# Will this change to a Trainium2 kernel pass its check?

The kernel runs 3 model parts in a row (pe, gru, lumina) on the 8 cores of one Trainium2 chip. It is written with Tile and Bass and kept as a source tree under src/, which a build step joins into one file. The check builds it, runs it in the instruction-level simulator with the race detector on, and compares the outputs with a reference. The source before the change passes.

## The change

~~~diff
--- a/src/pe/attention.py
+++ b/src/pe/attention.py
@@ -21,7 +21,7 @@
     if n == 0:
         s.ht.wait(nc.tensor, 10)
     if n == 1:
-        s.t1.wait(nc.tensor, max(count(turns, "dve", "kq", m) for m in (1, 2)))
+        s.t1.wait(nc.tensor, max(count(turns, "dve", "kq", m) for m in (2, 4)))
     q = slice(BLOCKS[b], BLOCKS[b] + Q)
     for kt in range(2):
         j = 2 * (n % PER) + kt
@@ -40,7 +40,7 @@
     if n % PER == 0:
         s.nd.wait(nc.tensor, 2 * b - 2)
     if n in (0, PER):
-        s.nk.wait(nc.tensor, count(turns, "dve", "XY", 4 if n == 0 else 1))
+        s.nk.wait(nc.tensor, count(turns, "dve", "XY", 6 if n == 0 else 3))
     s.vv.wait(nc.tensor, min(n + 1, 5))
     for kt in range(2):
         j = 2 * (n % PER) + kt
--- a/src/pe/config.py
+++ b/src/pe/config.py
@@ -6,5 +6,5 @@
 FIRST = 512
 G, E = 96, 64
 STEPS, SEQ = 6, 16
-GROUPS = {"K": ((0, 256), (256, 512), (768, 512)), "Q": ((0, 512), (512, 256), (768, 512))}
+GROUPS = {"K": ((0, 256), (256, 512), (768, 256), (1024, 256)), "Q": ((0, 256), (256, 512), (768, 512))}
 
--- a/src/pe/front.py
+++ b/src/pe/front.py
@@ -7,19 +7,20 @@
 def names(op, *numbers):
     return " ".join(f"{op}{n}" for n in numbers)
 LAST = attention.PER * len(attention.BLOCKS)
-PE = """H6 M H14 T0 H7 T1 H6 T2 B K0 T3 T4 x0 V0 Q0 T5 c0 c1 T6 c2 c3 K1 T7 T8 c4 c5 y0 T9 x1 k0 q0 V1 K2 k1 V2 x2 k2
-        s0 V3 s1 s2 w0 V4 s3 w1 Q1 s4 w2 s5 w3 y1 s6 w4 Q2a q1 s7 w5 Q2b s8 w6 s9 w7 y2 s10 w8 s11 w9 q2
-        """ + " ".join(f"s{n + 2} w{n}" for n in range(10, LAST - 2)) + f" w{LAST - 2} w{LAST - 1}"
-ACT = "T0 T1 W T2 B K0 T3 T4 V0 Q0 T5 c0 c1 T6 c2 c3 K1 T7 T8 c4 c5 T9 V1 K2 V2 e0 V3 e1 e2 V4 e3 Q1 e4 e5 e6 e7 Q2 " + names("e", *range(8, LAST))
-DVE = """S0 G0 N0 S1 G1 S2 N1 G2 A W N2 S3 G3 S4 N3 G4 S5 N4 G5 x0 S6 N5 G6 X0 S7 N6 G7 S8 N7 G8 S9 N8 G9 y0 N9
-         x1 Y0 X1 k0 q0 x2 X2 Z0 k1 k2 y1 Y1 Z1 q1 d0 y2 Y2 Z2 q2 d1 d2 d3 d4"""
-POOL = "R0 R1 R2 R3 R4 D0 R5 D1 R6 D2 R7 D3 R8 R9 D4 D5"
+PE = """H14 T0 H3 c0 c1 H3 T1 H3 c2 H3 T2 B K0 T3 Q0 c3 c4 c5 T4 x0 V0 T5 V1 T6 K1 T7 T8 y0 K2 T9 x1 k0 q0
+        x2 K3 V2a x3 V2b k1 k2 k3 s0 Q1a V3a s1 s2 w0 Q1b s3 w1 V3b y1 q1 s4 w2 V4 w3 s5 w4 s6 w5 Q2a s7 s8 w6 Q2b
+        s9 w7 s10 w8 y2 s11 w9 s12 w10 q2 s13 w11
+        """ + " ".join(f"s{n + 2} w{n}" for n in range(12, LAST - 2)) + f" w{LAST - 2} w{LAST - 1}"
+ACT = "T0 c0 c1 T1 c2 W T2 B K0 T3 Q0 c3 c4 c5 T4 V0 T5 V1 T6 K1 T7 T8 K2 T9 K3 V2 e0 e1 e2 Q1 e3 V3 e4 V4 e5 e6 e7 Q2 " + names("e", *range(8, LAST))
+DVE = """S0 G0 N0 S1 G1 S2 N1 G2 A W N2 S3 G3 S4 N3 G4 x0 S5 N4 G5 X0 S6 N5 G6 S7 N6 G7 S8 N7 G8 S9 N8 G9 y0 N9
+         x1 Y0 x2 X1 k0 x3 X2 q0 X3 Z0 k1 k2 k3 y1 q1 Y1 Z1 f0 d0 f1 y2 f2 Y2 Z2 q2 f3 d1 f4 f5 d2 f6 f7 d3 d4"""
+POOL = "R0 D0 D1 R1 D2 R2 D3 D4 R3 D5 R4 R5 R6 R7 R8 R9"
 TURNS = Turns(pe=PE, act=ACT, dve=DVE)
 UNIT = {"K": 0, "Q": 1, "k": 0, "q": 1, "x": 0, "y": 1, "X": 0, "Y": 1}
 def section(tc, a, t, k, ins, stream):
     nc, tk = tc.nc, {}
     s = Sems(tc, "pf", own="ws fg fin", pe="bm tr ct pj rt nr pv st2 po fl qt", act="be ht cs qb vv ex ln qs",
-             dve="vec st ag hr t1 qc ro sq nk kb bd cl fm rc nd", pool="ve rs wo cd bz")
+             dve="vec st ag hr t1 qc ro sq nk kb bd cl fm rc nd wo", pool="ve rs cd bz")
     def pe(order):
         for op, i, part in steps(order):
             m = 2 * i + UNIT.get(op, 0)
@@ -36,7 +37,7 @@
             elif op == "c":
                 qkv.table_block(nc, a, t, k, s, i)
             elif op == "V":
-                qkv.values(nc, a, t, s, TURNS, i)
+                qkv.values(nc, a, t, s, i, part)
             elif op in "KQ":
                 qkv.project(nc, a, t, s, TURNS, m, part)
             elif op in "sw":
@@ -80,6 +81,8 @@
                 qkv.bound(nc, t, s, TURNS, i)
             elif op == "d":
                 attention.divide(nc, a, t, k, s, i)
+            elif op == "f":
+                proj.fold_scale(nc, t, s, stream, tk, i)
             else:
                 qkv.combine(nc, a, t, s, TURNS, m)
     def pool(order):
@@ -94,22 +97,24 @@
     with tc.tile_critical(name="pe_front", done=done):
         tk.update(l_load.cond(nc, t, ins, stream))
         tk.update(load.first(nc, t, ins, stream))
+        load.tables(nc, t, ins, stream, tk, nc.gpsimd, 0)
+        pe("H6 M")
+        mod.silu(nc, a, t, s)
+        nc.scalar.preload_act_table_set("natural_log_exp_and_others")
+        load.tables(nc, t, ins, stream, tk, nc.scalar, 1)
         tk.update(load.second(nc, t, s, ins, stream, tk))
         tk.update(l_load.modulation(nc, t, ins, stream))
         tk.update(load.rows(nc, t, ins, stream))
         s.bz.up(nc.gpsimd.memset(t["bvrow"][:, :], 0.0))
         pool(POOL)
         pe(PE)
-        mod.silu(nc, a, t, s)
-        nc.scalar.preload_act_table_set("natural_log_exp_and_others")
         act(ACT)
         dve(DVE)
         attention.report(nc, a, t, s)
         s.vv.wait(nc.sync, 5)
-        s.ro.wait(nc.sync, 6)
+        s.ro.wait(nc.sync, 7)
         tk["w_mod"].append(l_load.w_mod(nc, t, ins, stream, 2))
         tk["w_down"] = load.down(nc, t, ins, stream, 1)
-        proj.fold_scale(nc, t, s, stream, tk, qkv.count(TURNS, "dve", "kq", 4))
         close(nc, a, s, done, "dve act pe pool", [(s.fg, ["flag", "send"])])
     return tk
 
--- a/src/pe/ln_a.py
+++ b/src/pe/ln_a.py
@@ -13,17 +13,17 @@
     b_a, one = t["gb_a"][:, 1, :], t["ones"][0:1, 0:1]
     for m in range(2):
         for ch in range(c.K):
-            pe.matmul(a.bank(5, 1, at=m), lhsT=t["wraw"][:, m, ch, :], rhs=b_a[:, ch : ch + 1], start=ch == 0, stop=False)
-        pe.matmul(a.bank(5, 1, at=m), lhsT=t["braw"][:, m, :], rhs=one, start=False, stop=True)
-    row = a.bank(5, 128, rows=slice(0, 1), at=64)
+            pe.matmul(a.bank(6, 1, at=m), lhsT=t["wraw"][:, m, ch, :], rhs=b_a[:, ch : ch + 1], start=ch == 0, stop=False)
+        pe.matmul(a.bank(6, 1, at=m), lhsT=t["braw"][:, m, :], rhs=one, start=False, stop=True)
+    row = a.bank(6, 128, rows=slice(0, 1), at=64)
     for ch in range(c.K):
         pe.matmul(row, lhsT=b_a[:, ch : ch + 1], rhs=t["wraw"][:, 2, ch, :], start=ch == 0, stop=False)
     s.bm.up(pe.matmul(row, lhsT=one, rhs=t["braw"][:, 2, :], start=False, stop=True))
 def store_biases(nc, a, t, s):
     s.bm.wait(nc.scalar, 1)
     s.bz.wait(nc.scalar, 1)
-    nc.scalar.copy(t["beff"][:, 0:2], a.bank(5, 2))
-    s.be.up(nc.scalar.copy(t["bvrow"][0:1, :], a.bank(5, 128, rows=slice(0, 1), at=64)))
+    nc.scalar.copy(t["beff"][:, 0:2], a.bank(6, 2))
+    s.be.up(nc.scalar.copy(t["bvrow"][0:1, :], a.bank(6, 128, rows=slice(0, 1), at=64)))
 def scale_weights(nc, t, s, stream, tk, eng, chunks):
     s.vec.wait(eng, 1)
     for ticket in tk["w"]:
--- a/src/pe/load.py
+++ b/src/pe/load.py
@@ -13,8 +13,6 @@
         if i in weights:
             m, name = weights[i]
             k["w"].append(stream.load(sp, t["wraw"][:, m, :, :], ins[name].rearrange("(p j) n -> p j n", j=8)))
-        if i in (4, 5):
-            k["cs"] += rope.load(stream, sp, ins[("pe_cos", "pe_sin")[i - 4]], t["csrow"], i - 4, ((0, 4), (512, 4), (1024, 2)))
     k["gb"] = [stream.load(act, t["gb_a"][:, j, :], ins[name].rearrange("(p j) -> p j", j=8)) for j, name in enumerate(("pe_g_a", "pe_b_a"))]
     k["b"] = [stream.load(act, t["braw"][:, j, :], ins[name][:].partition_broadcast(1)) for j, name in enumerate(("pe_b_q", "pe_b_k", "pe_b_v"))]
     return k
@@ -24,6 +22,8 @@
         nc.sync.dma_start(out=t["xo_g"][16 * s : 16 * s + 16, :], in_=g[s, bass.ds(pid * 16, 16), :])
     for n in range(2):
         nc.sync.dma_start(out=t["xo_e"][64 * n : 64 * n + 64, :], in_=ins["pe_x"][bass.ds(pid * 64, 64), 512 * n : 512 * n + 512])
+def tables(nc, t, ins, stream, tk, queue, j):
+    tk["cs"] += rope.load(stream, queue, ins[("pe_cos", "pe_sin")[j]], t["csrow"], j, ((0, 4), (512, 4), (1024, 2)))
 def second(nc, t, s, ins, stream, tk):
     k = {}
     for ticket in tk["w"] + tk["cs"] + tk["gb"] + tk["b"]:
--- a/src/pe/proj.py
+++ b/src/pe/proj.py
@@ -7,12 +7,10 @@
     return t["bc_" + own][0 : OWN[own], i + 1 if own == "g" else i, :]
 def place(a, own, n=0):
     return a.bank(n, rows=slice(0, 96)) if own == "g" else a.bank(2)
-def fold_scale(nc, t, s, stream, tk, ready):
-    s.ro.wait(nc.gpsimd, ready)
-    stream.need(nc.gpsimd, tk["ls_a"])
-    for ch in range(c.K):
-        stream.need(nc.gpsimd, tk["w_o"][ch // 4])
-        s.wo.up(nc.gpsimd.tensor_tensor(out=t["w_o"][:, ch, :], in0=t["w_o"][:, ch, :], in1=t["bc_g"][:, 0, :], op=ALU.mult))
+def fold_scale(nc, t, s, stream, tk, ch):
+    stream.need(nc.vector, tk["ls_a"])
+    stream.need(nc.vector, tk["w_o"][ch // 4])
+    s.wo.up(nc.vector.tensor_tensor(out=t["w_o"][:, ch, :], in0=t["w_o"][:, ch, :], in1=t["bc_g"][:, 0, :], op=ALU.mult))
 def prepare(nc, t, s, stream, tk):
     for ticket in (tk["b_o"], tk["ls_a"]):
         stream.need(nc.vector, ticket)
--- a/src/pe/qkv.py
+++ b/src/pe/qkv.py
@@ -5,8 +5,11 @@
 ALU = mybir.AluOpType
 AX = mybir.AxisListType
 OPS = ("KQ", "kq", "xy", "XY")
-BANK = (2, 3, 2, 6, 2, 7)
-TURN_BANK = (4, 5, 4, 6, 7, 7)
+BANK = (2, 3, 2, 3, 7, 6, 2)
+TURN_BANK = (4, 5, 4, 7, 5, 6, 7)
+BEFORE = {2: ("XY", 0), 3: ("XY", 1), 6: ("XY", 2)}
+TURN_BEFORE = {2: ("kq", 0), 4: ("kq", 1), 6: ("XY", 4), 3: ("kq", 6), 5: ("XY", 5)}
+V_BANK = 6
 def unit(m):
     name = "Q" if m % 2 else "K"
     return (0 if m % 2 else 1), *c.GROUPS[name][m // 2], name
@@ -35,13 +38,16 @@
     s.ct.wait(nc.scalar, x + 1)
     out = t[("cosT", "sinT")[j]][:, at : at + 128 * w].rearrange("q (p n) -> q p n", n=w)
     s.cs.up(nc.scalar.copy(out, a.bank_bf(4 + x % 2, 128 * w).rearrange("q (n p) -> q p n", n=w)))
+def freed(nc, s, turns, by):
+    if by:
+        ops, m = by
+        (s.nk if ops == "XY" else s.t1).wait(nc.tensor, count(turns, "dve", ops, m))
 def project(nc, a, t, s, turns, m, part=""):
     col, at, n, _ = unit(m)
     s.ws.wait(nc.tensor, 8)
     s.ht.wait(nc.tensor, (at + n) // 128)
-    if m in (2, 4):
-        s.nk.wait(nc.tensor, count(turns, "dve", "XY", m - 2))
-    s.vv.wait(nc.tensor, {3: 5, 5: 4}.get(m, 0))
+    freed(nc, s, turns, BEFORE.get(m))
+    s.vv.wait(nc.tensor, 5 if m == 5 else 0)
     for ch in range(4 if part == "b" else 0, 4 if part == "a" else c.K):
         last = nc.tensor.matmul(a.bank(BANK[m], n), lhsT=t["wqkv"][:, col, ch, :], rhs=t["hT"][:, ch, at : at + n], start=ch == 0, stop=ch == c.K - 1, skip_group_check=True)
     if part != "a":
@@ -55,12 +61,7 @@
     col, at, n, _ = unit(m)
     s.qb.wait(nc.tensor, count(turns, "act", "KQ", m))
     s.cs.wait(nc.tensor, 6)
-    if m == 2:
-        s.t1.wait(nc.tensor, count(turns, "dve", "kq", 0))
-    elif m == 4:
-        s.vv.wait(nc.tensor, 2)
-    elif m in (3, 5):
-        s.nk.wait(nc.tensor, count(turns, "dve", "XY", m))
+    freed(nc, s, turns, TURN_BEFORE.get(m))
     s.rt.up(nc.tensor.matmul(a.bank(TURN_BANK[m], n), lhsT=k.rot, rhs=t["qk0"][:, col, at : at + n], start=True, stop=True, skip_group_check=True))
 def combine(nc, a, t, s, turns, m):
     col, at, n, name = unit(m)
@@ -74,7 +75,7 @@
     s.qc.wait(nc.vector, turn)
     s.ro.up(nc.vector.tensor_tensor(out=t[name][:, cols], in0=q, in1=tmp, op=ALU.add))
 MARGIN = 1 + 1 / 64
-K_ALL, Q_UNITS, OTHER, BIAS, LARGER = 3, 4, 8, 11, 14
+K_ALL, Q_UNITS, OTHER, BIAS, LARGER = 4, 5, 8, 11, 14
 def square(nc, t, s, turns, m):
     col, at, n, _ = unit(m)
     q = t["qk0"][:, col, at : at + n]
@@ -97,28 +98,27 @@
     first = K_ALL if u == 0 else Q_UNITS + u
     n = Q_UNITS + u + 1 - first
     if u == 0:
-        s.nk.wait(v, max(count(turns, "dve", "XY", m) for m in (0, 2, 4)))
-        step(v.tensor_reduce(out=x[:, K_ALL : K_ALL + 1], in_=x[:, 0:3], axis=AX.X, op=ALU.max))
+        s.nk.wait(v, max(count(turns, "dve", "XY", m) for m in (0, 2, 4, 6)))
+        step(v.tensor_reduce(out=x[:, K_ALL : K_ALL + 1], in_=x[:, 0:K_ALL], axis=AX.X, op=ALU.max))
     for h in range(2):
         last = v.tensor_copy(x[64 * h : 64 * h + 64, OTHER : OTHER + n], x[64 - 64 * h : 128 - 64 * h, first : first + n])
     step(last)
     step(v.tensor_tensor(out=x[:, LARGER + 2 - n : LARGER + 2], in0=x[:, first : first + n], in1=x[:, OTHER : OTHER + n], op=ALU.max))
     s.bd.up(v.tensor_scalar(x[:, BIAS + u : BIAS + u + 1], x[:, LARGER + 1 : LARGER + 2], x[:, LARGER : LARGER + 1], -c.SCALE * c.HEAD / 2 * MARGIN, ALU.add, ALU.mult))
-def values(nc, a, t, s, turns, v):
-    if v == 3:
-        s.t1.wait(nc.tensor, count(turns, "dve", "kq", 4))
+def values(nc, a, t, s, v, part=""):
     s.ws.wait(nc.tensor, 8)
     s.ht.wait(nc.tensor, 2 * v + 2)
     s.be.wait(nc.tensor, 1)
-    s.vv.wait(nc.tensor, v - 1)
-    for i in range(2):
-        ps = a.bank(6 + v % 2, 128, at=128 * i)
+    s.vv.wait(nc.tensor, v)
+    for i in {"": (0, 1), "a": (0,), "b": (1,)}[part]:
+        ps = a.bank(V_BANK, 128, at=128 * i)
         for ch in range(c.K):
             nc.tensor.matmul(ps, lhsT=t["hT"][:, ch, 128 * (2 * v + i) : 128 * (2 * v + i) + 128], rhs=t["wqkv"][:, 2, ch, :], start=ch == 0, stop=False)
         last = nc.tensor.matmul(ps, lhsT=t["ones"][:, :], rhs=t["bvrow"][:, :], start=False, stop=True)
-    s.pv.up(last)
+    if part != "a":
+        s.pv.up(last)
 def store_values(nc, a, t, s, v):
     s.pv.wait(nc.scalar, v + 1)
     out = t["V"][:, 2 * v : 2 * v + 2, :].rearrange("p n (x d) -> p n x d", x=3)[:, :, 0::2, :]
-    s.vv.up(nc.scalar.copy(out, a.bank(6 + v % 2, 256).rearrange("p (n x d) -> p n x d", n=2, x=2)))
+    s.vv.up(nc.scalar.copy(out, a.bank(V_BANK, 256).rearrange("p (n x d) -> p n x d", n=2, x=2)))
 
~~~

## Review

The diff rewrites the order strings PE, ACT, DVE and POOL in src/pe/front.py and moves the cosine and sine table loads from load.first to load.tables. This read is to show how section turns each order letter into instructions before the change.

~~~text
$ cat -n src/pe/front.py | sed -n '1,80p'
1	from src.common.sems import Sems, close
2	from src.common.turns import Turns, steps
3	from src.common.warm import warm
4	from src.lumina import load as l_load
5	from src.lumina import mod
6	from src.pe import attention, attention_true_max, ln_a, load, proj, qkv
7	def names(op, *numbers):
8	    return " ".join(f"{op}{n}" for n in numbers)
9	LAST = attention.PER * len(attention.BLOCKS)
10	PE = """H6 M H14 T0 H7 T1 H6 T2 B K0 T3 T4 x0 V0 Q0 T5 c0 c1 T6 c2 c3 K1 T7 T8 c4 c5 y0 T9 x1 k0 q0 V1 K2 k1 V2 x2 k2
11	        s0 V3 s1 s2 w0 V4 s3 w1 Q1 s4 w2 s5 w3 y1 s6 w4 Q2a q1 s7 w5 Q2b s8 w6 s9 w7 y2 s10 w8 s11 w9 q2
12	        """ + " ".join(f"s{n + 2} w{n}" for n in range(10, LAST - 2)) + f" w{LAST - 2} w{LAST - 1}"
13	ACT = "T0 T1 W T2 B K0 T3 T4 V0 Q0 T5 c0 c1 T6 c2 c3 K1 T7 T8 c4 c5 T9 V1 K2 V2 e0 V3 e1 e2 V4 e3 Q1 e4 e5 e6 e7 Q2 " + names("e", *range(8, LAST))
14	DVE = """S0 G0 N0 S1 G1 S2 N1 G2 A W N2 S3 G3 S4 N3 G4 S5 N4 G5 x0 S6 N5 G6 X0 S7 N6 G7 S8 N7 G8 S9 N8 G9 y0 N9
15	         x1 Y0 X1 k0 q0 x2 X2 Z0 k1 k2 y1 Y1 Z1 q1 d0 y2 Y2 Z2 q2 d1 d2 d3 d4"""
16	POOL = "R0 R1 R2 R3 R4 D0 R5 D1 R6 D2 R7 D3 R8 R9 D4 D5"
17	TURNS = Turns(pe=PE, act=ACT, dve=DVE)
18	UNIT = {"K": 0, "Q": 1, "k": 0, "q": 1, "x": 0, "y": 1, "X": 0, "Y": 1}
19	def section(tc, a, t, k, ins, stream):
20	    nc, tk = tc.nc, {}
21	    s = Sems(tc, "pf", own="ws fg fin", pe="bm tr ct pj rt nr pv st2 po fl qt", act="be ht cs qb vv ex ln qs",
22	             dve="vec st ag hr t1 qc ro sq nk kb bd cl fm rc nd", pool="ve rs wo cd bz")
23	    def pe(order):
24	        for op, i, part in steps(order):
25	            m = 2 * i + UNIT.get(op, 0)
26	            if op == "M":
27	                mod.turn_cond(nc, a, t, k, s, stream, tk)
28	            elif op == "T":
29	                ln_a.transpose(nc, a, t, k, s, i)
30	            elif op == "B":
31	                ln_a.biases(nc, a, t, s, stream, tk)
32	            elif op == "H":
33	                warm(nc, a, t, i, 7)
34	            elif op in "xy":
35	                qkv.norms(nc, a, t, k, s, TURNS, m)
36	            elif op == "c":
37	                qkv.table_block(nc, a, t, k, s, i)
38	            elif op == "V":
39	                qkv.values(nc, a, t, s, TURNS, i)
40	            elif op in "KQ":
41	                qkv.project(nc, a, t, s, TURNS, m, part)
42	            elif op in "sw":
43	                (attention.scores if op == "s" else attention.weigh)(nc, a, t, s, TURNS, i)
44	            else:
45	                qkv.rotate(nc, a, t, k, s, TURNS, m)
46	    def act(order):
47	        for op, i, _ in steps(order):
48	            if op == "W":
49	                ln_a.scale_weights(nc, t, s, stream, tk, nc.scalar, range(4))
50	            elif op == "T":
51	                ln_a.evacuate(nc, a, t, s, i)
52	            elif op == "B":
53	                ln_a.store_biases(nc, a, t, s)
54	            elif op == "c":
55	                qkv.store_block(nc, a, t, s, i)
56	            elif op == "V":
57	                qkv.store_values(nc, a, t, s, i)
58	            elif op == "e":
59	                attention.exponentials(nc, a, t, s, i)
60	            else:
61	                qkv.add_bias(nc, a, t, s, TURNS, 2 * i + UNIT[op])
62	    def dve(order):
63	        for op, i, _ in steps(order):
64	            m = 2 * i + UNIT.get(op, 0)
65	            if op == "S":
66	                ln_a.stats(nc, t, s, stream, tk, i)
67	            elif op == "G":
68	                ln_a.aggregate(nc, t, s, i)
69	            elif op == "N":
70	                ln_a.normalize(nc, t, s, i)
71	            elif op == "A":
72	                ln_a.gain(nc, t, s, stream, tk)
73	            elif op == "W":
74	                ln_a.scale_weights(nc, t, s, stream, tk, nc.vector, range(4, 8))
75	            elif op in "xy":
76	                qkv.square(nc, t, s, TURNS, m)
77	            elif op in "XY":
78	                qkv.maximum(nc, a, t, s, TURNS, m)
79	            elif op == "Z":
80	                qkv.bound(nc, t, s, TURNS, i)
~~~

The lines mapped these letters: c is qkv.table_block, V qkv.values, K and Q qkv.project, x and y qkv.norms, X and Y qkv.maximum, Z qkv.bound; the waits lie in src/pe/qkv.py. That file, also in the diff, is read from its head: which banks and semaphores do table_block, project, rotate and combine use?

~~~text
$ cat -n src/pe/qkv.py | sed -n '1,80p'
1	from concourse import mybir
2	from src.common import rope
3	from src.pe import config as c
4	AF = mybir.ActivationFunctionType
5	ALU = mybir.AluOpType
6	AX = mybir.AxisListType
7	OPS = ("KQ", "kq", "xy", "XY")
8	BANK = (2, 3, 2, 6, 2, 7)
9	TURN_BANK = (4, 5, 4, 6, 7, 7)
10	def unit(m):
11	    name = "Q" if m % 2 else "K"
12	    return (0 if m % 2 else 1), *c.GROUPS[name][m // 2], name
13	def group(name, row):
14	    return 2 * max(g for g, (at, _) in enumerate(c.GROUPS[name]) if at <= row) + (name == "Q")
15	def count(turns, engine, ops, m):
16	    return turns(engine, ops, ops[m % 2], m // 2)
17	def duplicate(nc, t, s, stream, tk, x):
18	    stream.need(nc.gpsimd, tk["cs"][x])
19	    j, _, w, tile = block(x)
20	    for h in range(2):
21	        last = rope.duplicate(nc, t["csrow"], t["csdup"], slice(tile, tile + w), j, h)
22	    s.cd.up(last)
23	def block(x):
24	    return x // 3, *((0, 4, 0), (512, 4, 4), (1024, 2, 8))[x % 3]
25	def table_block(nc, a, t, k, s, x):
26	    j, at, w, tile = block(x)
27	    s.cd.wait(nc.tensor, x + 1)
28	    s.cs.wait(nc.tensor, x - 1)
29	    s.be.wait(nc.tensor, 1)
30	    for n in range(w):
31	        last = nc.tensor.transpose(a.bank_bf(4 + x % 2, 128, at=128 * n), t["csdup"][:, j, tile + n, :], k.ident)
32	    s.ct.up(last)
33	def store_block(nc, a, t, s, x):
34	    j, at, w, _ = block(x)
35	    s.ct.wait(nc.scalar, x + 1)
36	    out = t[("cosT", "sinT")[j]][:, at : at + 128 * w].rearrange("q (p n) -> q p n", n=w)
37	    s.cs.up(nc.scalar.copy(out, a.bank_bf(4 + x % 2, 128 * w).rearrange("q (n p) -> q p n", n=w)))
38	def project(nc, a, t, s, turns, m, part=""):
39	    col, at, n, _ = unit(m)
40	    s.ws.wait(nc.tensor, 8)
41	    s.ht.wait(nc.tensor, (at + n) // 128)
42	    if m in (2, 4):
43	        s.nk.wait(nc.tensor, count(turns, "dve", "XY", m - 2))
44	    s.vv.wait(nc.tensor, {3: 5, 5: 4}.get(m, 0))
45	    for ch in range(4 if part == "b" else 0, 4 if part == "a" else c.K):
46	        last = nc.tensor.matmul(a.bank(BANK[m], n), lhsT=t["wqkv"][:, col, ch, :], rhs=t["hT"][:, ch, at : at + n], start=ch == 0, stop=ch == c.K - 1, skip_group_check=True)
47	    if part != "a":
48	        s.pj.up(last)
49	def add_bias(nc, a, t, s, turns, m):
50	    col, at, n, _ = unit(m)
51	    s.be.wait(nc.scalar, 1)
52	    s.pj.wait(nc.scalar, count(turns, "pe", "KQ", m))
53	    s.qb.up(nc.scalar.activation(t["qk0"][:, col, at : at + n], a.bank(BANK[m], n), AF.Identity, bias=t["beff"][:, col : col + 1]))
54	def rotate(nc, a, t, k, s, turns, m):
55	    col, at, n, _ = unit(m)
56	    s.qb.wait(nc.tensor, count(turns, "act", "KQ", m))
57	    s.cs.wait(nc.tensor, 6)
58	    if m == 2:
59	        s.t1.wait(nc.tensor, count(turns, "dve", "kq", 0))
60	    elif m == 4:
61	        s.vv.wait(nc.tensor, 2)
62	    elif m in (3, 5):
63	        s.nk.wait(nc.tensor, count(turns, "dve", "XY", m))
64	    s.rt.up(nc.tensor.matmul(a.bank(TURN_BANK[m], n), lhsT=k.rot, rhs=t["qk0"][:, col, at : at + n], start=True, stop=True, skip_group_check=True))
65	def combine(nc, a, t, s, turns, m):
66	    col, at, n, name = unit(m)
67	    cols, turn = slice(at, at + n), count(turns, "dve", "kq", m)
68	    q, tmp = t["qk0"][:, col, cols], t["rope_tmp"][:, turn % 2, 0:n]
69	    s.cs.wait(nc.vector, 6)
70	    s.ro.wait(nc.vector, turn - 2)
71	    s.rt.wait(nc.vector, count(turns, "pe", "kq", m))
72	    s.t1.up(nc.vector.tensor_tensor(out=tmp, in0=a.bank(TURN_BANK[m], n), in1=t["sinT"][:, cols], op=ALU.mult))
73	    s.qc.up(nc.vector.tensor_tensor(out=q, in0=q, in1=t["cosT"][:, cols], op=ALU.mult))
74	    s.qc.wait(nc.vector, turn)
75	    s.ro.up(nc.vector.tensor_tensor(out=t[name][:, cols], in0=q, in1=tmp, op=ALU.add))
76	MARGIN = 1 + 1 / 64
77	K_ALL, Q_UNITS, OTHER, BIAS, LARGER = 3, 4, 8, 11, 14
78	def square(nc, t, s, turns, m):
79	    col, at, n, _ = unit(m)
80	    q = t["qk0"][:, col, at : at + n]
~~~

The lines gave table_block banks 4 and 5, and line 29 makes the tensor queue wait for be 1, a line the diff leaves in place. New PE puts c0 and c1 ahead of B; hazards: this be wait, moved banks, renumbered nk, t1 and vv counts, new table queues. Which lines in src raise or await be or bm?

~~~text
$ grep -rnE '\b(be|bm)\.(up|wait)|\bbe\b|\bbm\b' src
src/pe/front.py:21:    s = Sems(tc, "pf", own="ws fg fin", pe="bm tr ct pj rt nr pv st2 po fl qt", act="be ht cs qb vv ex ln qs",
src/pe/ln_a.py:21:    s.bm.up(pe.matmul(row, lhsT=one, rhs=t["braw"][:, 2, :], start=False, stop=True))
src/pe/ln_a.py:23:    s.bm.wait(nc.scalar, 1)
src/pe/ln_a.py:26:    s.be.up(nc.scalar.copy(t["bvrow"][0:1, :], a.bank(5, 128, rows=slice(0, 1), at=64)))
src/pe/qkv.py:29:    s.be.wait(nc.tensor, 1)
src/pe/qkv.py:51:    s.be.wait(nc.scalar, 1)
src/pe/qkv.py:112:    s.be.wait(nc.tensor, 1)
~~~

The one raise of be is ln_a.py line 26 in store_biases, behind the bm wait of line 23; bm is raised at line 21 in biases, which is PE letter B. The import of Sems in front.py names src.common.sems. How do Sems, up and wait behave, and can a wait be dropped?

~~~text
$ grep -rnE . src/common/sems.py
1:ENGINES = {"pe": "tensor", "act": "scalar", "dve": "vector", "pool": "gpsimd"}
2:class Sem:
3:    def __init__(self, tc, name):
4:        self.sem = tc.alloc_semaphore(name)
5:        self.n = self.base = 0
6:        self.seen = {}
7:    def rebase(self):
8:        self.base = self.n
9:        return self
10:    def count(self):
11:        return self.n - self.base
12:    def up(self, inst, by=1):
13:        inst.then_inc(self.sem, by)
14:        self.n += by
15:        return self.count()
16:    def wait(self, engine, value):
17:        key = str(engine.engine)
18:        value += self.base
19:        if value > self.base and value > self.seen.get(key, 0):
20:            engine.wait_ge(self.sem, value)
21:            self.seen[key] = value
22:class Sems:
23:    banks = {}
24:    @classmethod
25:    def start(cls):
26:        cls.banks.clear()
27:    def __init__(self, tc, section, own="", **by_engine):
28:        for name in own.split():
29:            setattr(self, name, Sem(tc, f"{section}_{name}"))
30:        for engine, names in by_engine.items():
31:            bank = self.banks.setdefault(engine, [])
32:            for i, name in enumerate(names.split()):
33:                if i == len(bank):
34:                    bank.append(Sem(tc, f"{engine}_{i}"))
35:                assert not hasattr(self, name), name
36:                setattr(self, name, bank[i].rebase())
37:def close(nc, a, s, done, engines, early=(), dram=(), most=None, late=()):
38:    named = [n for _, names in early for n in names]
39:    for sem, names in early:
40:        done[(sem.sem, sem.n)] = a.whole(*names)
(45 lines in all)
~~~

Alongside the semaphore file, the import in front.py names src.common.turns as the source of steps and Turns. The read is to answer whether steps yields the letters of an order string in the order written, and whether Turns reorders or checks them in any way.

~~~text
$ cat -n src/common/turns.py | sed -n '1,50p'
1	def steps(program):
2	    for step in program.split():
3	        part = step[-1] if step[-1] in "ab" and len(step) > 1 else ""
4	        yield step[0], int(step[1 : len(step) - len(part)] or 0), part
5	class Turns:
6	    def __init__(self, **programs):
7	        self.programs = {e: list(steps(p)) for e, p in programs.items()}
8	    def __call__(self, engine, ops, op, number):
9	        n = 0
10	        for o, i, part in self.programs[engine]:
11	            if o in ops and part != "a":
12	                n += 1
13	                if (o, i) == (op, number):
14	                    return n
15	        raise KeyError((engine, op, number))
~~~

Sem.wait issues a real wait whenever its value exceeds the base and the engine has not already seen it, so be 1 stays for c0; steps yields letters in written order. Left to settle: the emission order in section. Does the tile_critical block build PE and ACT once, in string order?

~~~text
$ cat -n src/pe/front.py | sed -n '80,120p'
80	                qkv.bound(nc, t, s, TURNS, i)
81	            elif op == "d":
82	                attention.divide(nc, a, t, k, s, i)
83	            else:
84	                qkv.combine(nc, a, t, s, TURNS, m)
85	    def pool(order):
86	        for op, i, _ in steps(order):
87	            if op == "R":
88	                ln_a.rstd(nc, t, k, s, i)
89	            else:
90	                qkv.duplicate(nc, t, s, stream, tk, i)
91	    done = {}
92	    a.used.clear()
93	    attention_true_max.expect_to_skip(tc)
94	    with tc.tile_critical(name="pe_front", done=done):
95	        tk.update(l_load.cond(nc, t, ins, stream))
96	        tk.update(load.first(nc, t, ins, stream))
97	        tk.update(load.second(nc, t, s, ins, stream, tk))
98	        tk.update(l_load.modulation(nc, t, ins, stream))
99	        tk.update(load.rows(nc, t, ins, stream))
100	        s.bz.up(nc.gpsimd.memset(t["bvrow"][:, :], 0.0))
101	        pool(POOL)
102	        pe(PE)
103	        mod.silu(nc, a, t, s)
104	        nc.scalar.preload_act_table_set("natural_log_exp_and_others")
105	        act(ACT)
106	        dve(DVE)
107	        attention.report(nc, a, t, s)
108	        s.vv.wait(nc.sync, 5)
109	        s.ro.wait(nc.sync, 6)
110	        tk["w_mod"].append(l_load.w_mod(nc, t, ins, stream, 2))
111	        tk["w_down"] = load.down(nc, t, ins, stream, 1)
112	        proj.fold_scale(nc, t, s, stream, tk, qkv.count(TURNS, "dve", "kq", 4))
113	        close(nc, a, s, done, "dve act pe pool", [(s.fg, ["flag", "send"])])
114	    return tk
~~~

Together with the block in front.py, src/pe/load.py is named by the diff as the place where tables now appends to tk cs. This read is to show whether first creates cs, where ls_a and w_o enter tk, and what the two queues carry.

~~~text
$ cat -n src/pe/load.py | sed -n '1,60p'
1	from concourse import bass
2	from src.common import rope
3	from src.pe import config as c
4	VECS = (("pe_g_m", 0, 8), ("pe_b_m", 8, 8), ("pe_b_up", 16, 32))
5	BC = ("pe_ls_a", "pe_ls_m", "pe_b_down")
6	def first(nc, t, ins, stream):
7	    k = {"w": [], "cs": []}
8	    sp, act = nc.sync, nc.scalar
9	    x = ins["pe_x"].rearrange("(n p) d -> p n d", p=128)
10	    weights = {1: (1, "pe_w_k"), 2: (0, "pe_w_q"), 3: (2, "pe_w_v")}
11	    for i in range(c.TILES):
12	        k["x", i] = stream.load(sp, t["x"][:, i, :], x[:, i, :])
13	        if i in weights:
14	            m, name = weights[i]
15	            k["w"].append(stream.load(sp, t["wraw"][:, m, :, :], ins[name].rearrange("(p j) n -> p j n", j=8)))
16	        if i in (4, 5):
17	            k["cs"] += rope.load(stream, sp, ins[("pe_cos", "pe_sin")[i - 4]], t["csrow"], i - 4, ((0, 4), (512, 4), (1024, 2)))
18	    k["gb"] = [stream.load(act, t["gb_a"][:, j, :], ins[name].rearrange("(p j) -> p j", j=8)) for j, name in enumerate(("pe_g_a", "pe_b_a"))]
19	    k["b"] = [stream.load(act, t["braw"][:, j, :], ins[name][:].partition_broadcast(1)) for j, name in enumerate(("pe_b_q", "pe_b_k", "pe_b_v"))]
20	    return k
21	def own_rows(nc, t, ins, pid):
22	    g = ins["pe_x"][c.FIRST :, :].rearrange("(t s) d -> t s d", t=c.STEPS)
23	    for s in range(c.STEPS):
24	        nc.sync.dma_start(out=t["xo_g"][16 * s : 16 * s + 16, :], in_=g[s, bass.ds(pid * 16, 16), :])
25	    for n in range(2):
26	        nc.sync.dma_start(out=t["xo_e"][64 * n : 64 * n + 64, :], in_=ins["pe_x"][bass.ds(pid * 64, 64), 512 * n : 512 * n + 512])
27	def second(nc, t, s, ins, stream, tk):
28	    k = {}
29	    for ticket in tk["w"] + tk["cs"] + tk["gb"] + tk["b"]:
30	        stream.need(nc.sync, ticket)
31	    k["vec"] = [stream.load(nc.sync, t["vrow"][row : row + n, :], ins[name].rearrange("(c p) -> c p", p=128)) for name, row, n in VECS]
32	    k["ls_a"] = row(nc, t, ins, stream, 0)
33	    w_o, w_up = (ins[n].rearrange("(c p) n -> p c n", p=128) for n in ("pe_w_o", "pe_w_up"))
34	    k["w_o"] = [stream.load(nc.sync, t["w_o"][:, 4 * m : 4 * m + 4, :], w_o[:, 4 * m : 4 * m + 4, :]) for m in range(2)]
35	    for half in range(2):
36	        k["w_up", half] = [stream.load(nc.sync, t[f"w_up{half}"][:, 2 * m : 2 * m + 2, :], w_up[:, 2 * m : 2 * m + 2, 2048 * half : 2048 * half + 2048]) for m in range(4)]
37	    k["b_o"] = stream.load(nc.sync, t["b_o"][:, :], ins["pe_b_o"][:].partition_broadcast(1))
38	    s.hr.wait(nc.sync, c.TILES)
39	    return k
40	def row(nc, t, ins, stream, j):
41	    return stream.load(nc.sync, t["bc_g"][:, j, :], ins[BC[j]][:].partition_broadcast(128))
42	def rows(nc, t, ins, stream):
43	    k = {"bc": [row(nc, t, ins, stream, j) for j in (1, 2)], "bc_e": []}
44	    for n in range(2):
45	        for ticket in k["bc"]:
46	            stream.need(nc.sync, ticket)
47	        k["bc_e"].append(stream.load(nc.sync, t["bc_e"][64 * n : 64 * n + 64, :, :], t["bc_g"][64 * n : 64 * n + 64, 1:3, 512 * n : 512 * n + 512]))
48	    return k
49	def down(nc, t, ins, stream, part):
50	    w = ins["pe_w_down"].rearrange("(c p) n -> p c n", p=128)
51	    return [stream.load(nc.sync, t["w_down"][:, 4 * m : 4 * m + 4, :], w[:, 4 * m : 4 * m + 4, :]) for m in range(4 * part, 4 * part + 4)]
~~~

The grep put the raise of bm and be in src/pe/ln_a.py. This read is to show what biases and store_biases wait for, and whether transpose or evacuate, which stand beside c0 on the tensor and scalar queues, take any part in raising be.

~~~text
$ cat -n src/pe/ln_a.py | sed -n '1,80p'
1	from concourse import mybir
2	from src.common import norm
3	from src.pe import config as c
4	AF = mybir.ActivationFunctionType
5	ALU = mybir.AluOpType
6	def gain(nc, t, s, stream, tk):
7	    stream.need(nc.vector, tk["gb"][0])
8	    s.vec.up(nc.vector.tensor_copy(t["gain"][:, :], t["gb_a"][:, 0, :]))
9	def biases(nc, a, t, s, stream, tk):
10	    pe = nc.tensor
11	    for ticket in [tk["gb"][1]] + tk["w"] + tk["b"]:
12	        stream.need(pe, ticket)
13	    b_a, one = t["gb_a"][:, 1, :], t["ones"][0:1, 0:1]
14	    for m in range(2):
15	        for ch in range(c.K):
16	            pe.matmul(a.bank(5, 1, at=m), lhsT=t["wraw"][:, m, ch, :], rhs=b_a[:, ch : ch + 1], start=ch == 0, stop=False)
17	        pe.matmul(a.bank(5, 1, at=m), lhsT=t["braw"][:, m, :], rhs=one, start=False, stop=True)
18	    row = a.bank(5, 128, rows=slice(0, 1), at=64)
19	    for ch in range(c.K):
20	        pe.matmul(row, lhsT=b_a[:, ch : ch + 1], rhs=t["wraw"][:, 2, ch, :], start=ch == 0, stop=False)
21	    s.bm.up(pe.matmul(row, lhsT=one, rhs=t["braw"][:, 2, :], start=False, stop=True))
22	def store_biases(nc, a, t, s):
23	    s.bm.wait(nc.scalar, 1)
24	    s.bz.wait(nc.scalar, 1)
25	    nc.scalar.copy(t["beff"][:, 0:2], a.bank(5, 2))
26	    s.be.up(nc.scalar.copy(t["bvrow"][0:1, :], a.bank(5, 128, rows=slice(0, 1), at=64)))
27	def scale_weights(nc, t, s, stream, tk, eng, chunks):
28	    s.vec.wait(eng, 1)
29	    for ticket in tk["w"]:
30	        stream.need(eng, ticket)
31	    for ch in chunks:
32	        out, w, g = t["wqkv"][:, :, ch, :], t["wraw"][:, :, ch, :], t["gain"][:, ch : ch + 1]
33	        if eng is nc.scalar:
34	            s.ws.up(eng.activation(out, w, AF.Copy, scale=g))
35	        else:
36	            s.ws.up(eng.tensor_scalar(out, w, g, None, ALU.mult))
37	def stats(nc, t, s, stream, tk, i):
38	    stream.need(nc.vector, tk["x", i])
39	    raw = t["raw"][:, i % 2, :]
40	    for j in range(2):
41	        s.st.up(nc.vector.bn_stats(out=raw[:, 6 * j : 6 * j + 6], in_=t["x"][:, i, 512 * j : 512 * j + 512]))
42	def aggregate(nc, t, s, i):
43	    s.st.wait(nc.vector, 2 * i + 2)
44	    s.ag.up(nc.vector.bn_aggr(out=t["mv"][:, i, :], in_=t["raw"][:, i % 2, :]))
45	def rstd(nc, t, k, s, i):
46	    s.ag.wait(nc.gpsimd, i + 1)
47	    s.rs.up(norm.rstd(nc, t["mv"][:, i, 1:2], t["rs"][:, i : i + 1], k.mhalf[:, 0:1], c.EPS, s.ve))
48	def normalize(nc, t, s, i):
49	    s.rs.wait(nc.vector, i + 1)
50	    s.tr.wait(nc.vector, i - 2)
51	    s.hr.up(norm.normalize(nc, t[f"hrow{i % 3}"][:, :], t["x"][:, i, :], t["mv"][:, i, 0:1], t["rs"][:, i : i + 1]))
52	def transpose(nc, a, t, k, s, i):
53	    s.hr.wait(nc.tensor, i + 1)
54	    s.ht.wait(nc.tensor, i - 1)
55	    ps, h = a.bank_bf(i % 2), t[f"hrow{i % 3}"]
56	    for ch in range(c.K):
57	        last = nc.tensor.transpose(ps[:, 128 * ch : 128 * ch + 128], h[:, ch :: c.K], k.ident)
58	    s.tr.up(last)
59	def evacuate(nc, a, t, s, i):
60	    s.tr.wait(nc.scalar, i + 1)
61	    ps = a.bank_bf(i % 2).rearrange("p (c r) -> p c r", c=c.K)
62	    s.ht.up(nc.scalar.copy(t["hT"][:, :, 128 * i : 128 * i + 128], ps))
~~~

The block emits each of PE and ACT once; with the change H6 and M are emitted ahead of PE, and silu, the preload of the activation table and the table loads ahead of load.second. first creates cs, second adds ls_a and w_o before use; bm rises in biases alone, while transpose and evacuate raise tr and ht. Still open: does Tile keep each engine's order inside tile_critical?

~~~text
$ grep -rnE 'tile_critical|critical section|[Dd]eadlock|program order' docs
(library or docs, not printed)
~~~

The same diff also moves the projections, rotations and values to new banks, so their waits need the other half of src/pe/qkv.py. This read is to show which bank norms uses, what maximum and square wait for and raise, and how the old values call guarded banks 6 and 7.

~~~text
$ cat -n src/pe/qkv.py | sed -n '76,126p'
76	MARGIN = 1 + 1 / 64
77	K_ALL, Q_UNITS, OTHER, BIAS, LARGER = 3, 4, 8, 11, 14
78	def square(nc, t, s, turns, m):
79	    col, at, n, _ = unit(m)
80	    q = t["qk0"][:, col, at : at + n]
81	    s.qb.wait(nc.vector, count(turns, "act", "KQ", m))
82	    if m > 1:
83	        s.nr.wait(nc.vector, count(turns, "pe", "xy", m - 2))
84	    s.sq.up(nc.vector.tensor_tensor(out=t[f"sq{m % 2}"][:, 0:n], in0=q, in1=q, op=ALU.mult))
85	def norms(nc, a, t, k, s, turns, m):
86	    n = unit(m)[2]
87	    s.sq.wait(nc.tensor, count(turns, "dve", "xy", m))
88	    s.nr.up(nc.tensor.matmul(a.bank(BANK[m], n), lhsT=k.head_mean, rhs=t[f"sq{m % 2}"][:, 0:n], start=True, stop=True, skip_group_check=True))
89	def maximum(nc, a, t, s, turns, m):
90	    n, at = unit(m)[2], (Q_UNITS if m % 2 else 0) + m // 2
91	    s.nr.wait(nc.vector, count(turns, "pe", "xy", m))
92	    s.nk.up(nc.vector.tensor_reduce(out=t["ksm"][:, at : at + 1], in_=a.bank(BANK[m], n), axis=AX.X, op=ALU.max))
93	def bound(nc, t, s, turns, u):
94	    v, x = nc.vector, t["ksm"]
95	    s.nk.wait(v, count(turns, "dve", "XY", 2 * u + 1))
96	    step = lambda inst: s.kb.wait(v, s.kb.up(inst))
97	    first = K_ALL if u == 0 else Q_UNITS + u
98	    n = Q_UNITS + u + 1 - first
99	    if u == 0:
100	        s.nk.wait(v, max(count(turns, "dve", "XY", m) for m in (0, 2, 4)))
101	        step(v.tensor_reduce(out=x[:, K_ALL : K_ALL + 1], in_=x[:, 0:3], axis=AX.X, op=ALU.max))
102	    for h in range(2):
103	        last = v.tensor_copy(x[64 * h : 64 * h + 64, OTHER : OTHER + n], x[64 - 64 * h : 128 - 64 * h, first : first + n])
104	    step(last)
105	    step(v.tensor_tensor(out=x[:, LARGER + 2 - n : LARGER + 2], in0=x[:, first : first + n], in1=x[:, OTHER : OTHER + n], op=ALU.max))
106	    s.bd.up(v.tensor_scalar(x[:, BIAS + u : BIAS + u + 1], x[:, LARGER + 1 : LARGER + 2], x[:, LARGER : LARGER + 1], -c.SCALE * c.HEAD / 2 * MARGIN, ALU.add, ALU.mult))
107	def values(nc, a, t, s, turns, v):
108	    if v == 3:
109	        s.t1.wait(nc.tensor, count(turns, "dve", "kq", 4))
110	    s.ws.wait(nc.tensor, 8)
111	    s.ht.wait(nc.tensor, 2 * v + 2)
112	    s.be.wait(nc.tensor, 1)
113	    s.vv.wait(nc.tensor, v - 1)
114	    for i in range(2):
115	        ps = a.bank(6 + v % 2, 128, at=128 * i)
116	        for ch in range(c.K):
117	            nc.tensor.matmul(ps, lhsT=t["hT"][:, ch, 128 * (2 * v + i) : 128 * (2 * v + i) + 128], rhs=t["wqkv"][:, 2, ch, :], start=ch == 0, stop=False)
118	        last = nc.tensor.matmul(ps, lhsT=t["ones"][:, :], rhs=t["bvrow"][:, :], start=False, stop=True)
119	    s.pv.up(last)
120	def store_values(nc, a, t, s, v):
121	    s.pv.wait(nc.scalar, v + 1)
122	    out = t["V"][:, 2 * v : 2 * v + 2, :].rearrange("p n (x d) -> p n x d", x=3)[:, :, 0::2, :]
123	    s.vv.up(nc.scalar.copy(out, a.bank(6 + v % 2, 256).rearrange("p (n x d) -> p n x d", n=2, x=2)))
~~~

The diff renumbers the t1 and nk counts in src/pe/attention.py for score 1 and for weigh 0 and PER. This read is to show which banks scores and weigh write and which waits stand before them, so that the shared banks 2 to 7 can be weighed.

~~~text
$ cat -n src/pe/attention.py | sed -n '1,75p'
1	from concourse import mybir
2	from src.common import attend
3	from src.common.warm import warm
4	from src.pe import config as c
5	from src.pe.qkv import BIAS, count, group
6	AF = mybir.ActivationFunctionType
7	ALU = mybir.AluOpType
8	AX = mybir.AxisListType
9	BLOCKS = (0, 256, 512, 768, 1024)
10	Q, PER = 256, 5
11	FLOOR, UNSAFE = 2.0**-60, 2.0**-58
12	def head(h):
13	    return slice(64 * h, 64 * h + 64)
14	def pair_of(n):
15	    return (0, 4)[n % 2]
16	def scores(nc, a, t, s, turns, n):
17	    b = n // PER
18	    units = (group("Q", BLOCKS[b]), group("K", 256 * (n % PER)))
19	    s.ex.wait(nc.tensor, n - 1)
20	    s.ro.wait(nc.tensor, max(count(turns, "dve", "kq", m) for m in units))
21	    if n == 0:
22	        s.ht.wait(nc.tensor, 10)
23	    if n == 1:
24	        s.t1.wait(nc.tensor, max(count(turns, "dve", "kq", m) for m in (1, 2)))
25	    q = slice(BLOCKS[b], BLOCKS[b] + Q)
26	    for kt in range(2):
27	        j = 2 * (n % PER) + kt
28	        for h in range(2):
29	            last = nc.tensor.matmul(a.bank(pair_of(n) + h, Q, at=Q * kt), lhsT=t["K"][head(h), 128 * j : 128 * j + 128], rhs=t["Q"][head(h), q], start=True, stop=True, skip_group_check=True)
30	    s.st2.up(last)
31	def exponentials(nc, a, t, s, n):
32	    u = group("Q", BLOCKS[n // PER]) // 2
33	    s.bd.wait(nc.scalar, u + 1)
34	    s.st2.wait(nc.scalar, n + 1)
35	    s.po.wait(nc.scalar, n - 2)
36	    s.ex.up(nc.scalar.activation(t["PT"][:, n % 3, :], a.bank(pair_of(n), 1024), AF.Exp, bias=t["ksm"][:, BIAS + u : BIAS + u + 1], scale=c.SCALE))
37	def weigh(nc, a, t, s, turns, n):
38	    b = n // PER
39	    s.ex.wait(nc.tensor, n + 1)
40	    if n % PER == 0:
41	        s.nd.wait(nc.tensor, 2 * b - 2)
42	    if n in (0, PER):
43	        s.nk.wait(nc.tensor, count(turns, "dve", "XY", 4 if n == 0 else 1))
44	    s.vv.wait(nc.tensor, min(n + 1, 5))
45	    for kt in range(2):
46	        j = 2 * (n % PER) + kt
47	        for h in range(2):
48	            last = nc.tensor.matmul(a.bank(2 + b % 2, Q, at=Q * h), lhsT=t["V"][:, j, 64 * h : 64 * h + 128], rhs=t["PT"][:, n % 3, 512 * h + Q * kt : 512 * h + Q * kt + Q],
49	                                    start=j == 0 and h == 0, stop=j == c.TILES - 1, skip_group_check=True)
50	    s.po.up(last)
51	def slots(t, b, h):
52	    at = BLOCKS[b]
53	    if at < c.FIRST:
54	        return t["send"][head(h), at // 64 : at // 64 + 4, c.G :], lambda x: x.rearrange("p (r i) -> p r i", r=4)
55	    step = (at - c.FIRST) // 128
56	    out = t["send"][head(h), :, 0 : c.G].rearrange("p r (t i) -> p t r i", t=6)[:, step : step + 2, :, :]
57	    return out, lambda x: x.rearrange("p (t r i) -> p t r i", t=2, r=8)
58	def divide(nc, a, t, k, s, b):
59	    v, bank, last = nc.vector, 2 + b % 2, b + 1 == len(BLOCKS)
60	    s.po.wait(v, PER * b + PER)
61	    cl, rc = t["cl"][:, b % 2, :], t["rc"][:, b % 2, :]
62	    for h in range(2):
63	        s.cl.up(v.tensor_scalar(cl[head(h)], a.bank(bank, Q, rows=head(1 - h), at=Q * h), FLOOR, None, ALU.max))
64	    s.cl.wait(v, 2 * b + 2)
65	    s.fm.up(v.tensor_reduce(out=t["fm"][:, b : b + 1], in_=cl, axis=AX.X, op=ALU.min))
66	    if last:
67	        s.cl.wait(nc.scalar, 2 * b + 2)
68	        s.rc.wait(nc.scalar, b - 1)
69	        s.nd.wait(nc.scalar, 2 * b - 2)
70	        s.ln.wait(nc.scalar, s.ln.up(attend.log_sums(nc, cl, rc)))
71	        s.ln.up(attend.inverse(nc, rc))
72	        cross_minimum(nc, a, t, k, s)
73	        s.ln.wait(v, 2)
74	    else:
75	        s.rc.up(v.reciprocal(rc, cl))
~~~

The docs grep pointed to docs/trainium-docs/programming-models/02-tile.md, line 118, where a section body is raw Bass, in which Tile puts no wait from one of the body's instructions to another; norms uses BANK, values 6 and 7, weigh 2 and 3. Read there next: does that passage leave each engine's traced order fixed, so that c0 cannot move behind B?

~~~text
$ cat -n docs/trainium-docs/programming-models/02-tile.md | sed -n '114,165p'
(library or docs, not printed)
~~~

The passage says that a section body is raw Bass, so one body instruction gets no wait on another from Tile; nothing in the lines lets c0 move behind B. The be wait does not come out. The run is to answer: does the changed kernel stop with engines waiting on each other?

## Verdict

1. The change moves c0 and c1 ahead of B in PE and in ACT, and moves the biases from bank 5 to bank 6. It leaves qkv.py line 29 in table_block: the tensor queue waits for be 1.
2. Before, B stood ahead of c0 in both strings.
3. Now the tensor queue reaches c0 behind T0 and waits for be 1. The grep over src shows one raise of be, ln_a.py line 26, in store_biases on the scalar queue; it follows a wait for bm (line 23), raised at line 21 by PE's B, which stands behind c0.
4. The scalar queue also stops first at its own c0, waiting for ct 1 (qkv.py line 35), raised by table_block at line 32. Both queues stand still. Sem.wait (sems.py lines 16-21) issues this wait, and steps keeps the written order.
5. Banks: K1, Q1 and K3 wait for nk of X0, Y0 and X1; k1, k2, k3, q1 and q2 have TURN_BEFORE waits; V waits for be and the previous vv in bank 6, Q2 for vv 5; scores 1 waits for k2 in bank 5, weigh 0 and 5 for X3 and Y1. The PE, ACT and DVE orders of K/Q, k/q and x/y agree. No bank hazard was found.
6. The internals of the table loads in rope.load stay unread and open, but weigh less than the cycle.

Forecast: deadlock.

## The check

~~~text
tile_stack_pe_gru_lumina.py: 50 modules, 2193 lines
E   concourse.bass_interp.DeadlockException: Deadlock detected!
Core 5 deadlocked waiting for Sem116 (act_0), sem=0 is_ge 1 in I-473
Core 5 deadlocked waiting for Sem107 (pe_2), sem=0 is_ge 1 in I-1063
Core 5 deadlocked waiting for Sem119 (act_3), sem=0 is_ge 1 in I-1249
Core 5 deadlocked waiting for Sem126 (dve_2), sem=5 is_ge 6 in I-426
Core 5 deadlocked waiting for Sem127 (dve_3), sem=4 is_ge 10 in I-366
(cores stuck: [0, 1, 2, 3, 4, 5, 6, 7]; every core's waits and its program are in check.log)
1 failed
~~~

## Finding the cause

The output answers yes: act_0 stays at 0 of 1 on the tensor queue, with pe_2 and act_3 also stuck. Before line 29 of table_block is cured, whatever else its be wait covered matters: turn_cond runs on PE ahead of c0. Which banks does src give to turn_cond and silu?

~~~text
$ grep -rnE 'bank(_bf)?\(' src
src/pe/proj.py:9:    return a.bank(n, rows=slice(0, 96)) if own == "g" else a.bank(2)
src/pe/proj.py:28:                pe.matmul(a.bank(2, rows=slice(64 * f, 64 * f + 64)), lhsT=t["ones"][0:1, 0:64], rhs=t["lb_o"][:, 512 * f : 512 * f + 512], start=False, stop=False, skip_group_check=True)
src/pe/proj.py:35:                last = nc.tensor.matmul(a.bank(2, rows=slice(64 * f, 64 * f + 64)), lhsT=t["recv"][:, ch, c.G :], rhs=t["w_o"][:, ch, 512 * f : 512 * f + 512], start=False, stop=ch == 7, skip_group_check=True)
src/pe/mlp.py:17:    ps = a.bank(UP_BANKS[m % 4], 160)
src/pe/mlp.py:23:    s.ge.up(nc.scalar.activation(t["hid"][:, m, :], a.bank(UP_BANKS[m % 4], 160), AF.Gelu_apprx_tanh, bias=t["vec"][:, 16 + m : 17 + m]))
src/pe/mlp.py:28:        last = nc.tensor.matmul(a.bank(2 + n, rows=slice(0, 96)), lhsT=t["hid"][:, m, 0:96], rhs=t["w_down"][:, m, 512 * n : 512 * n + 512], start=i == 0, stop=i == M - 1)
src/pe/mlp.py:32:        last = nc.tensor.matmul(a.bank(6, rows=slice(64 * n, 64 * n + 64)), lhsT=t["hid"][:, i, 96:160], rhs=t["w_down"][:, i, 512 * n : 512 * n + 512], start=i == 0, stop=i == M - 1)
src/pe/mlp.py:40:    s.fy.up(nc.vector.tensor_tensor(out=tmp, in0=a.bank(2 + n if own == "g" else 6, rows=rows), in1=bc(t, own, "ls_m")[:, cols], op=ALU.mult))
src/pe/attention_true_max.py:20:                ps = a.bank(h, w)
src/pe/attention_true_max.py:26:            ps = a.bank_bf(4 + h, 128, rows=row)
src/pe/attention_true_max.py:37:                nc.tensor.matmul(a.bank(pair + h, Q, at=Q * kt), lhsT=t["K"][head(h), 128 * j : 128 * j + 128], rhs=t["Q"][head(h), q], start=True, stop=False)
src/pe/attention_true_max.py:38:                nc.tensor.matmul(a.bank(pair + h, Q, at=Q * kt), lhsT=t["ones"][row, :], rhs=t["nmT"][row, :], start=False, stop=True)
src/pe/attention_true_max.py:40:        nc.scalar.activation(p, a.bank(pair, 1024), AF.Exp, scale=c.SCALE)
src/pe/attention_true_max.py:44:                nc.tensor.matmul(a.bank(bank, Q, at=Q * h), lhsT=t["V"][:, j, 64 * h : 64 * h + 128], rhs=p[:, 512 * h + Q * kt : 512 * h + Q * kt + Q],
src/pe/attention_true_max.py:48:        nc.vector.reciprocal(rc, a.bank(bank, Q, rows=head(1 - h), at=Q * h))
src/pe/attention_true_max.py:50:        attend.weigh(nc, out, cut(a.bank(bank, Q, rows=head(h), at=Q * h)), cut(rc))
src/pe/ln_m.py:12:    s.vt.up(nc.tensor.transpose(a.bank_bf(3, 48, at=64), t["vrow"][:, :], k.ident[0:48, 0:48]))
src/pe/ln_m.py:15:    s.vec.up(nc.scalar.copy(t["vec"][:, :], a.bank_bf(3, 48, at=64)))
src/pe/ln_m.py:34:    s.fm.up(norm.fold_mix(nc, a.bank(3, 2), k.mix2, mv(t, "e")))
src/pe/ln_m.py:37:    s.fo.up(nc.vector.tensor_copy(mv(t, "e"), a.bank(3, 2)))
src/pe/ln_m.py:55:            ps = a.bank_bf(4 + ch // 5, 96, at=128 * (ch % 5))
src/pe/ln_m.py:62:            last = nc.tensor.transpose(a.bank_bf(3 - j // 2, 128, at=128 * (j % 2)), h[:, 128 * j : 128 * j + 128], k.ident)
src/pe/ln_m.py:77:            scale(nc, t, s, eng, ch, t["h2T"][:, ch, 0:96], a.bank_bf(4 + ch // 5, 96, at=128 * (ch % 5)))
src/pe/ln_m.py:81:                scale(nc, t, s, eng, 4 * f + j, t["h2T"][:, 4 * f + j, 96:160], a.bank_bf(3 - j // 2, 64, at=128 * (j % 2) + 64 * f))
src/pe/ln_a.py:16:            pe.matmul(a.bank(6, 1, at=m), lhsT=t["wraw"][:, m, ch, :], rhs=b_a[:, ch : ch + 1], start=ch == 0, stop=False)
src/pe/ln_a.py:17:        pe.matmul(a.bank(6, 1, at=m), lhsT=t["braw"][:, m, :], rhs=one, start=False, stop=True)
src/pe/ln_a.py:18:    row = a.bank(6, 128, rows=slice(0, 1), at=64)
src/pe/ln_a.py:25:    nc.scalar.copy(t["beff"][:, 0:2], a.bank(6, 2))
src/pe/ln_a.py:26:    s.be.up(nc.scalar.copy(t["bvrow"][0:1, :], a.bank(6, 128, rows=slice(0, 1), at=64)))
src/pe/ln_a.py:55:    ps, h = a.bank_bf(i % 2), t[f"hrow{i % 3}"]
src/pe/ln_a.py:61:    ps = a.bank_bf(i % 2).rearrange("p (c r) -> p c r", c=c.K)
src/pe/attention.py:29:            last = nc.tensor.matmul(a.bank(pair_of(n) + h, Q, at=Q * kt), lhsT=t["K"][head(h), 128 * j : 128 * j + 128], rhs=t["Q"][head(h), q], start=True, stop=True, skip_group_check=True)
src/pe/attention.py:36:    s.ex.up(nc.scalar.activation(t["PT"][:, n % 3, :], a.bank(pair_of(n), 1024), AF.Exp, bias=t["ksm"][:, BIAS + u : BIAS + u + 1], scale=c.SCALE))
src/pe/attention.py:48:            last = nc.tensor.matmul(a.bank(2 + b % 2, Q, at=Q * h), lhsT=t["V"][:, j, 64 * h : 64 * h + 128], rhs=t["PT"][:, n % 3, 512 * h + Q * kt : 512 * h + Q * kt + Q],
src/pe/attention.py:63:        s.cl.up(v.tensor_scalar(cl[head(h)], a.bank(bank, Q, rows=head(1 - h), at=Q * h), FLOOR, None, ALU.max))
src/pe/attention.py:79:        s.nd.up(attend.weigh(nc, out, cut(a.bank(bank, Q, rows=head(h), at=Q * h)), cut(rc[head(h)])))
src/pe/attention.py:87:    s.fl.up(nc.tensor.matmul(a.bank(0, 128, rows=slice(0, 1)), lhsT=t["fm"][:, 5:6], rhs=k.ident32[:, :], start=True, stop=True))
src/pe/attention.py:92:    s.fm.up(v.tensor_reduce(out=t["fm"][0:1, 6:7], in_=a.bank(0, 128, rows=slice(0, 1)), axis=AX.X, op=ALU.min))
src/pe/qkv.py:34:        last = nc.tensor.transpose(a.bank_bf(4 + x % 2, 128, at=128 * n), t["csdup"][:, j, tile + n, :], k.ident)
src/pe/qkv.py:40:    s.cs.up(nc.scalar.copy(out, a.bank_bf(4 + x % 2, 128 * w).rearrange("q (n p) -> q p n", n=w)))
(120 lines in all)
~~~

Those 40 of 120 lines did not reach lumina or common, so turn_cond, silu and warm are still unplaced; within src/pe, ln_a uses bank 6 and table_block banks 4 and 5. front.py line 5 imports mod from src.lumina. Where do turn_cond and silu put their bank, and what do they raise and await?

~~~text
$ grep -rnE 'def |bank|\.up\(|\.wait\(' src/lumina/mod.py
7:def turn_cond(nc, a, t, k, s, stream, tk):
9:    s.qt.up(nc.tensor.transpose(a.bank_bf(6, 12), t["lvrow"][:, :], k.ident[0:12, 0:12]))
10:def silu(nc, a, t, s):
11:    s.qt.wait(nc.scalar, 1)
12:    s.qs.up(nc.scalar.activation(t["condb"][:, :], a.bank_bf(6, 12), AF.Silu))
13:def product(nc, a, t, s, stream, tk, chunks):
17:            last = nc.tensor.matmul(a.bank(7, c.W, rows=slice(32 * n, 32 * n + 1)), lhsT=t["condb"][:, ch : ch + 1], rhs=t["w_mod"][:, ch, c.W * n : c.W * n + c.W], start=ch == 0, stop=False)
18:def bias(nc, a, t, s, stream, tk):
22:        last = nc.tensor.matmul(a.bank(7, c.W, rows=row), lhsT=t["ones"][row, 0:1], rhs=t["bmod"][row, :], start=False, stop=True)
23:    s.mb.up(last)
24:def store(nc, a, t, s):
25:    s.mb.wait(nc.scalar, 1)
28:        s.mv.up(nc.scalar.copy(t["modv"][row, :], a.bank(7, c.W, rows=row)))
29:def gather(tc, t):
33:def columns(nc, a, t, k, s, stream, ticket):
35:    s.mt.up(nc.tensor.transpose(a.bank(0, 72), t["modrow"][:, :], k.ident32[0:72, 0:72]))
36:def store_columns(nc, a, t, s):
37:    s.mt.wait(nc.vector, 1)
38:    ps = a.bank(0, 72)
41:    s.mc.up(nc.vector.tensor_scalar(t["scaleT"][:, :], ps, 1.0, None, ALU.add))
~~~

turn_cond writes and silu reads bank 6, which biases now writes; transpose waits at T2 for ht 1 (ln_a.py line 54), raised on the scalar queue behind silu, so B keeps its order. Next to settle for the moved table loads: where is the Stream class, and what do its load and need wait for?

~~~text
$ grep -rnE 'class Stream|def (load|need)\(|then_inc|wait_ge|[Tt]icket' src/common
src/common/stream.py:2:class Stream:
src/common/stream.py:7:    def load(self, queue, out, in_):
src/common/stream.py:14:            queue.wait_ge(sem, 16 * turn)
src/common/stream.py:15:        queue.dma_start(out=out, in_=in_).then_inc(sem, 16)
src/common/stream.py:18:    def need(self, engine, ticket):
src/common/stream.py:19:        sem, value = ticket
src/common/stream.py:22:            engine.wait_ge(sem, value)
src/common/rope.py:1:def load(stream, queue, source, csrow, j, blocks):
src/common/rope.py:2:    tickets, tile = [], 0
src/common/rope.py:5:        tickets.append(stream.load(queue, csrow[:, j, tile : tile + w, :], src))
src/common/rope.py:7:    return tickets
src/common/sems.py:13:        inst.then_inc(self.sem, by)
src/common/sems.py:20:            engine.wait_ge(self.sem, value)
~~~

The grep put Stream in src/common/stream.py, where load at lines 14 and 15 makes the issuing queue wait for an earlier turn of the same semaphore. Since the change issues table loads from the gpsimd and scalar queues, the question is how semaphores are chosen and which earlier load each one then waits for.

~~~text
$ cat -n src/common/stream.py | sed -n '1,30p'
1	DEPTH = 12
2	class Stream:
3	    def __init__(self, tc):
4	        self.tc = tc
5	        self.rings = {}
6	        self.seen = {}
7	    def load(self, queue, out, in_):
8	        key = str(queue.engine)
9	        if key not in self.rings:
10	            self.rings[key] = [0, [self.tc.alloc_semaphore(f"load_{key.split('.')[-1]}_{i}") for i in range(DEPTH)]]
11	        ring = self.rings[key]
12	        turn, sem = ring[0] // DEPTH, ring[1][ring[0] % DEPTH]
13	        if turn:
14	            queue.wait_ge(sem, 16 * turn)
15	        queue.dma_start(out=out, in_=in_).then_inc(sem, 16)
16	        ring[0] += 1
17	        return sem, 16 * (turn + 1)
18	    def need(self, engine, ticket):
19	        sem, value = ticket
20	        key = (str(engine.engine), sem.num)
21	        if value > self.seen.get(key, 0):
22	            engine.wait_ge(sem, value)
23	            self.seen[key] = value
~~~

Stream keeps twelve semaphores per issuing queue, and each later turn waits for an earlier load of that same queue, so the new table loads do not meet the be cycle. One moved semaphore remains: wo went from the pool list to the dve list. Which lines in src raise or await wo or touch w_o?

~~~text
$ grep -rnE '\bwo\b|w_o"\]|\.ro\.wait' src/pe
src/pe/proj.py:12:    stream.need(nc.vector, tk["w_o"][ch // 4])
src/pe/proj.py:13:    s.wo.up(nc.vector.tensor_tensor(out=t["w_o"][:, ch, :], in0=t["w_o"][:, ch, :], in1=t["bc_g"][:, 0, :], op=ALU.mult))
src/pe/proj.py:32:            last = nc.tensor.matmul(place(a, own, n), lhsT=t["recv"][:, ch, 0 : c.G], rhs=t["w_o"][:, ch, 512 * n : 512 * n + 512], start=False, stop=ch == 7, skip_group_check=True)
src/pe/proj.py:35:                last = nc.tensor.matmul(a.bank(2, rows=slice(64 * f, 64 * f + 64)), lhsT=t["recv"][:, ch, c.G :], rhs=t["w_o"][:, ch, 512 * f : 512 * f + 512], start=False, stop=ch == 7, skip_group_check=True)
src/pe/front.py:23:             dve="vec st ag hr t1 qc ro sq nk kb bd cl fm rc nd wo", pool="ve rs cd bz")
src/pe/front.py:115:        s.ro.wait(nc.sync, 7)
src/pe/attention.py:20:    s.ro.wait(nc.tensor, max(count(turns, "dve", "kq", m) for m in units))
src/pe/load.py:34:    k["w_o"] = [stream.load(nc.sync, t["w_o"][:, 4 * m : 4 * m + 4, :], w_o[:, 4 * m : 4 * m + 4, :]) for m in range(2)]
src/pe/qkv.py:71:    s.ro.wait(nc.vector, turn - 2)
~~~

The be wait of table_block is the line in question, and check.log holds each core's program and waits. The question for this output is whether the tensor queue stops at the first table_block, before any transpose of csdup, and which entries name act_0 on that queue.

~~~text
$ grep -rnE 'Core 0 deadlocked|I-473|I-1063\b' check.log
18: Core 5 deadlocked waiting for Sem116 (act_0), sem=0 is_ge 1 in instruction I-473
19: Core 5 deadlocked waiting for Sem107 (pe_2), sem=0 is_ge 1 in instruction I-1063
551: Core 2 deadlocked waiting for Sem116 (act_0), sem=0 is_ge 1 in instruction I-473
552: Core 2 deadlocked waiting for Sem107 (pe_2), sem=0 is_ge 1 in instruction I-1063
3675: Core 4 deadlocked waiting for Sem116 (act_0), sem=0 is_ge 1 in instruction I-473
3676: Core 4 deadlocked waiting for Sem107 (pe_2), sem=0 is_ge 1 in instruction I-1063
3735: Core 3 deadlocked waiting for Sem116 (act_0), sem=0 is_ge 1 in instruction I-473
3736: Core 3 deadlocked waiting for Sem107 (pe_2), sem=0 is_ge 1 in instruction I-1063
5996: Core 7 deadlocked waiting for Sem116 (act_0), sem=0 is_ge 1 in instruction I-473
5997: Core 7 deadlocked waiting for Sem107 (pe_2), sem=0 is_ge 1 in instruction I-1063
7605: Core 1 deadlocked waiting for Sem116 (act_0), sem=0 is_ge 1 in instruction I-473
7606: Core 1 deadlocked waiting for Sem107 (pe_2), sem=0 is_ge 1 in instruction I-1063
9903: Core 6 deadlocked waiting for Sem116 (act_0), sem=0 is_ge 1 in instruction I-473
9904: Core 6 deadlocked waiting for Sem107 (pe_2), sem=0 is_ge 1 in instruction I-1063
9937: I-474:  PE Matmult out=[dt.bfloat16@banks45_set+128:[[2048, 128], [1, 128]]] in=[dt.bfloat16@timed_kernel/cst_94_set:[[640, 128], [1, 128]], dt.bfloat16@timed_kernel/csdup_134_set+128:[[2560, 128], [1, 128]]] start_tensor_calc=True stop_ [WORKER 1] Core 0 deadlocked
9938: Core 0 deadlocked waiting for Sem116 (act_0), sem=0 is_ge 1 in instruction I-473
9939: Core 0 deadlocked waiting for Sem107 (pe_2), sem=0 is_ge 1 in instruction I-1063
9940: Core 0 deadlocked waiting for Sem119 (act_3), sem=0 is_ge 1 in instruction I-1249
9941: Core 0 deadlocked waiting for Sem126 (dve_2), sem=5 is_ge 6 in instruction I-426
9942: Core 0 deadlocked waiting for Sem127 (dve_3), sem=4 is_ge 10 in instruction I-366
15157: I-4730:  PE Matmult out=[dt.float32@banks23_set+512:[[1024, 128], [1, 192]]] in=[dt.bfloat16@timed_kernel/lwqkv_190_set+960:[[3456, 128], [1, 192]], dt.bfloat16@timed_kernel/hn2_229_set+256:[[1536, 128], [1, 128]]] start_tensor_calc=False stop_tensor_calc=False tile_size=(128, 128) tile_position=(0, 0)  layer=ti
15158: I-4731:  PE Matmult out=[dt.float32@banks23_set+512:[[1024, 128], [1, 192]]] in=[dt.bfloat16@timed_kernel/lwqkv_190_set+1536:[[3456, 128], [1, 192]], dt.bfloat16@timed_kernel/hn2_229_set+512:[[1536, 128], [1, 128]]] start_tensor_calc=False stop_tensor_calc=False tile_size=(128, 128) tile_position=(0, 0)  layer=t
15159: I-4732:  PE Matmult out=[dt.float32@banks23_set+512:[[1024, 128], [1, 192]]] in=[dt.bfloat16@timed_kernel/lwqkv_190_set+2112:[[3456, 128], [1, 192]], dt.bfloat16@timed_kernel/hn2_229_set+768:[[1536, 128], [1, 128]]] start_tensor_calc=False stop_tensor_calc=False tile_size=(128, 128) tile_position=(0, 0)  layer=t
[cut]
~~~

The log shows I-473, the first table transpose on PE, stuck on act_0, and I-1063, the scalar copy to cosT, on pe_2; wo has no explicit wait in src/pe. The question for the run is whether dropping the be wait of table_block alone lets the kernel pass, with B still ordered after silu.

act_0 is be: the tensor queue stands at I-473, the first transpose of c0, waiting for be 1. store_biases raises be (ln_a.py line 26) after a wait for bm, which PE letter B raises (line 21). The change put c0 and c1 ahead of B in PE and in ACT, so the tensor queue waits for what it has yet to start, and the scalar queue stands at I-1063 waiting for ct (pe_2). Before the change the biases lay in bank 5, which c1 overwrites, and V0, ahead of c0 in PE, had already waited for be 1 on the tensor queue, so Sem.wait issued nothing for the line in table_block; the change moved the biases to bank 6 but kept that line. Removing it opens no race seen so far: banks 4 and 5 hold no biases, and biases in bank 6 follow silu's read because T2 waits for ht 1, raised behind silu.

~~~diff
--- a/src/pe/qkv.py
+++ b/src/pe/qkv.py
@@ -29,7 +29,6 @@
     j, at, w, tile = block(x)
     s.cd.wait(nc.tensor, x + 1)
     s.cs.wait(nc.tensor, x - 1)
-    s.be.wait(nc.tensor, 1)
     for n in range(w):
         last = nc.tensor.transpose(a.bank_bf(4 + x % 2, 128, at=128 * n), t["csdup"][:, j, tile + n, :], k.ident)
     s.ct.up(last)
~~~

The kernel likely passes: c0 and c1 run once their duplicates are ready, B follows T2, and K0, the rotations and the values keep their waits. The remaining risk is a second fault in the new bank plan or orders, which the deadlock would have hidden.

~~~text
tile_stack_pe_gru_lumina.py: 50 modules, 2192 lines
Relative error of output 0 in the simulator: 3.136e-03
Relative error of output 1 in the simulator: 4.563e-03
Relative error of output 2 in the simulator: 5.006e-03
1 passed
~~~

## Why

In src/pe/front.py the change put c0 ahead of B and V0 in PE, and ahead of B in ACT, while table_block in src/pe/qkv.py kept its wait for be 1. Before, V0's wait came first, so Sem.wait issued none at c0; now it did. store_biases raises be after bm, which PE's B raises behind c0, and ACT stood at its own c0, waiting for ct. The run stopped with I-473 on act_0 and I-1063 on pe_2; with only that be wait removed, the kernel passed. The runs do not isolate whether moving the biases to bank 6 was needed.

The run stopped where the tensor queue's first issued wait for be stood ahead of B, and passed where that wait stood behind B, at V0, as in the source before and the last version.

Read before the verdict: src/pe/front.py:1-80, src/pe/qkv.py:1-80, src/common/turns.py:1-50, src/pe/front.py:80-120, src/pe/load.py:1-60, src/pe/ln_a.py:1-80, src/pe/qkv.py:76-126, src/pe/attention.py:1-75, docs/trainium-docs/programming-models/02-tile.md:114-165.
